# Will this change to a Trainium2 kernel pass its check?

The kernel runs 3 model parts in a row (glmedge, zamba, falcon3) on the 8 cores of one Trainium2 chip. It is written with Tile and Bass and kept as a source tree under src/, which a build step joins into one file. The check builds it, runs it in the instruction-level simulator with the race detector on, and compares the outputs with a reference. The source before the change passes.

## The change

~~~diff
--- a/src/common/consts.py
+++ b/src/common/consts.py
@@ -1,18 +1,17 @@
 from src.common.types import BF16, F32, OP
 PLAN = [
-    ("ident", "const", 0, [128, 128], BF16), ("identf", "const", 256, [128, 128], F32), ("tri", "const", 768, [128, 128], F32),
-    ("onesf", "const", 1280, [128, 128], F32), ("ones", "const", 1792, [128, 128], BF16), ("mask", "const", 2048, [128, 128], BF16),
+    ("ident", "const", 0, [128, 128], BF16), ("identf", "const", 256, [128, 128], F32), ("tri", "const", 768, [128, 128], BF16),
+    ("ones", "const", 1792, [128, 128], BF16), ("mask", "const", 2048, [128, 128], BF16),
     ("maskT", "const", 2304, [128, 128], BF16), ("perm", "const", 2560, [128, 128], BF16), ("pick", "const", 2816, [128, 8, 128], BF16),
     ("eps6", "const", 6112, [128, 1], F32), ("eps5", "const", 6144, [128, 1], F32),
 ]
-IDENT, PERM, TRI, MASKS, PICK, QM = 10, 12, 3, 5, 9, 10
+IDENT, PERM, TRI, MASKS, PICK, QM = 9, 11, 3, 5, 9, 10
 def emit(k):
     dve, pool, s, t = k.dve, k.pool, k.s, k.t
     done = lambda i: i.then_inc(s.const_dve, 1)
     made = lambda i: i.then_inc(s.const_pool, 1)
     made(pool.memset(t.identf[:], 0.0))
     done(dve.memset(t.ones[:], 1.0))
-    done(dve.memset(t.onesf[:], 1.0))
     done(dve.memset(t.mask[:], 0.0))
     done(dve.memset(t.maskT[:], 0.0))
     done(dve.memset(t.cosd[:], 1.0))
@@ -28,8 +27,8 @@
     to, of = (a[:, 0:64].rearrange("p (i two) -> p i two", two=2) for a in (t.perm, t.ident))
     done(dve.tensor_scalar(out=to[:, :, 0], in0=of[:, :, 1], scalar1=-1.0, scalar2=None, op0=OP.mult))
     done(dve.tensor_copy(to[:, :, 1], of[:, :, 0]))
-    pool.wait_ge(s.const_dve, 4)
-    made(pool.affine_select(out=t.tri[:], in_=t.onesf[:], compare_op=OP.is_ge, fill=0.0, base=0, pattern=[[1, 128]], channel_multiplier=-1))
+    pool.wait_ge(s.const_dve, 3)
+    made(pool.affine_select(out=t.tri[:], in_=t.ones[:], compare_op=OP.is_ge, fill=0.0, base=0, pattern=[[1, 128]], channel_multiplier=-1))
     made(pool.affine_select(out=t.mask[:], in_=t.mask[:], compare_op=OP.is_ge, fill=-1e30, base=0, pattern=[[-1, 128]], channel_multiplier=1))
     made(pool.affine_select(out=t.maskT[:], in_=t.maskT[:], compare_op=OP.is_ge, fill=-1e30, base=0, pattern=[[1, 128]], channel_multiplier=-1))
     made(pool.memset(t.pick[:], 0.0))
--- a/src/common/sems.py
+++ b/src/common/sems.py
@@ -8,9 +8,9 @@
     oproj_pe oproj_dve oproj_act ss_pe ss_dve
     ffn_pe ffn_dve ffn_act down_pe down_dve down_act add_pe x2_dve x2_act
     zc_dve zc_act zp_pe zu_dve dt_pe dt_dve dt_act run_pe run_dve run_tp run_act
-    cv_pe cv_act cv_dve lk_pe lk_act vd_pe vd_dve z_pe zs_dve z_dve z_act
+    cv_pe cv_act cv_dve lk_pe lk_act vd_pe vd_dve z_pe zs_dve z_dve z_act z_pool
     fd_pe fd_act fd_dve mx_pe gt_dve gt_act zo_pe zo_dve zo_act x3_dve
-    kt_pe kt_dve kt_act fx_dve fx_act fx_pool fx_pe x3_here fin_here
+    kt_pe kt_dve kt_act fx_dve fx_act fx_pe x3_here fin_here
     out_pe out_act y_sent yo_done sent told entered
     end_pe end_act end_dve end_pool
 """
--- a/src/falcon3/attend.py
+++ b/src/falcon3/attend.py
@@ -5,7 +5,7 @@
     t, s = k.t, k.s
     k.pe.wait_ge(s.const_pool, consts.QM)
     k.pe.wait_ge(s.kt_dve, 8)
-    k.pe.wait_ge(s.fx_dve, 10)
+    k.pe.wait_ge(s.fx_dve, 9)
     for i in range(4):
         for c in range(2):
             for n in range(4):
@@ -15,29 +15,29 @@
     t, s, ps = k.t, k.s, k.bank[1][:, 0:257]
     stat = [t.fstat[:, i:i + 1] for i in range(4)]
     k.dve.wait_ge(s.fx_pe, 3)
-    softmax.shift(k, ps, stat, config.SCALE, s.fx_dve, 10)
-    k.act.wait_ge(s.fx_dve, 12)
+    softmax.shift(k, ps, stat, config.SCALE, s.fx_dve, 9)
+    k.act.wait_ge(s.fx_dve, 11)
     softmax.exponent(k, t.fp[:, 0:257], ps, stat[1], stat[2], config.SCALE).then_inc(s.fx_act, 1)
-    k.dve.wait_ge(s.fx_act, 5)
-    softmax.divide(k, [(t.fp[:, 0:257], stat[3])], stat, s.fx_dve, 12)
+    k.dve.wait_ge(s.fx_act, 6)
+    softmax.divide(k, [(t.fp[:, 0:257], stat[3])], stat, s.fx_dve, 11)
 def turn(k):
     t, s = k.t, k.s
     half, row = k.bank[1].bitcast(BF16), k.bank[1][:, 128:256]
-    k.pe.wait_ge(s.fx_dve, 14)
+    k.pe.wait_ge(s.fx_dve, 13)
     for h in range(2):
         k.pe.transpose(half[:, h * 128:(h + 1) * 128], t.fp[:, h * 128:(h + 1) * 128], t.ident[:])
     k.pe.matmul(row, t.fp[:, 256:257].to_broadcast([128, 128]), t.ident[:], start=True, stop=True).then_inc(s.fx_pe, 1)
     k.dve.wait_ge(s.fx_pe, 4)
     k.dve.tensor_copy(t.fpT[:].rearrange("p h n j -> p (h n j)"), half[:, 0:256]).then_inc(s.fx_dve, 1)
     k.dve.tensor_copy(t.fpb[:].rearrange("p n j -> p (n j)"), row).then_inc(s.fx_dve, 1)
-    k.dve.wait_ge(s.fx_dve, 16)
+    k.dve.wait_ge(s.fx_dve, 15)
     wide = [128, 4, 4, 2]
     for c in range(2):
         k.dve.tensor_tensor(out=t.fnew[:, c], in0=t.fa[:, 6 + c, :].rearrange("p (n i) -> p n i", n=4).unsqueeze(3).to_broadcast(wide),
                             in1=t.fpb[:, :, 0:8].rearrange("p n (i g) -> p n i g", g=2), op=OP.mult).then_inc(s.fx_dve, 1)
 def mix(k):
     t, s, ps = k.t, k.s, k.bank[1]
-    k.pe.wait_ge(s.fx_dve, 16)
+    k.pe.wait_ge(s.fx_dve, 15)
     for i in range(2):
         k.pe.wait_ge(s.full[plan.V[i]], plan.FULL_V[i])
     for c in range(2):
@@ -47,7 +47,7 @@
                 last = k.pe.matmul(ps[:, 32 * c + 2 * b:32 * c + 2 * b + 2], cache[:, h, c * 128:(c + 1) * 128], t.fpT[:, h, b // 4, i:i + 2], start=h == 0, stop=h == 1)
     last.then_inc(s.fx_pe, 1)
     k.dve.wait_ge(s.fx_pe, 5)
-    k.dve.wait_ge(s.fx_dve, 18)
+    k.dve.wait_ge(s.fx_dve, 17)
     flat = lambda a: a.rearrange("p c n i g -> p (c n i g)")
     k.dve.tensor_tensor(out=t.fmT[:].rearrange("p c b g -> p (c b g)"), in0=flat(t.fnew[:]), in1=ps[:, 0:64], op=OP.add).then_inc(s.fx_dve, 1)
 
--- a/src/falcon3/final.py
+++ b/src/falcon3/final.py
@@ -6,11 +6,10 @@
     k.dve.wait_ge(s.fin_here, 16)
     for i in range(2):
         k.dve.tensor_tensor(out=t.fsum[:, i, :], in0=two(t.fin[:, 4 * i:4 * i + 2, :]), in1=two(t.fin[:, 4 * i + 2:4 * i + 4, :]), op=OP.add).then_inc(s.fx_dve, 1)
-    k.dve.wait_ge(s.fx_dve, 22)
+    k.dve.wait_ge(s.fx_dve, 21)
     a, b = (t.fsum[:, i, :].rearrange("p (h n i) -> p n h i", h=2, n=16) for i in range(2))
     k.dve.tensor_tensor(out=t.fy[:], in0=a, in1=b, op=OP.add).then_inc(s.fx_dve, 1)
-    k.pe.wait_ge(s.fx_dve, 23)
-    k.pe.wait_ge(s.z_dve, 3)
+    k.pe.wait_ge(s.fx_dve, 22)
     k.pe.wait_ge(s.fd_act, 12)
     for j, bank in enumerate(BANKS):
         ps = k.bank[bank].bitcast(BF16)
--- a/src/falcon3/oproj.py
+++ b/src/falcon3/oproj.py
@@ -3,7 +3,7 @@
 from src.falcon3 import config, plan
 def project(k):
     t, s, ps = k.t, k.s, k.bank[1]
-    k.pe.wait_ge(s.fx_dve, 19)
+    k.pe.wait_ge(s.fx_dve, 18)
     for i in range(2):
         k.pe.wait_ge(s.full[plan.O[i]], plan.FULL_O[i])
     for n in range(16):
@@ -12,7 +12,7 @@
     last.then_inc(s.fx_pe, 1)
     k.dve.wait_ge(s.fx_pe, 6)
     four = lambda a: a.rearrange("p (r m i) -> p r m i", r=8, m=2)
-    k.dve.scalar_tensor_tensor(out=four(t.part[:]), in0=t.xr[:, :, 64:96].rearrange("p r (m i) -> p r m i", m=2), scalar=config.SHARE, in1=four(ps[:, 0:256]), op0=OP.mult, op1=OP.add).then_inc(s.fx_dve, 1)
-    k.pool.wait_ge(s.fx_dve, 20)
+    k.dve.scalar_tensor_tensor(out=four(t.part[:]), in0=t.xr[:, :, 32:64].rearrange("p r (m i) -> p r m i", m=2), scalar=config.SHARE, in1=four(ps[:, 0:256]), op0=OP.mult, op1=OP.add).then_inc(s.fx_dve, 1)
+    k.pool.wait_ge(s.fx_dve, 19)
     exchange.to_all(k, t.fin[:], t.part[:], s.fin_here, s.sent)
 
--- a/src/falcon3/plan.py
+++ b/src/falcon3/plan.py
@@ -2,9 +2,9 @@
 S5, S4 = 5 * 8192, 4 * 8192
 PLAN = [
     ("kT", "keys", 0, [128, 16, 2, 258], BF16), ("qm", "keys", 16512, [128, 2, 4, 136], BF16), ("yo", "keys", 0, [32, 2048], BF16),
-    ("m_x3", "message", 16000, [128, 8, 96], BF16), ("xr", "message", 14464, [128, 8, 96], BF16),
+    ("m_x3", "message", 16000, [128, 8, 64], BF16), ("xr", "message", 14464, [128, 8, 64], BF16),
     ("fin", "weights", S4, [128, 8, 256], BF16),
-    ("sx", "weights", S5, [128, 2, 2, 16], BF16), ("rx", "weights", S5 + 3776, [128, 2, 2, 16], BF16), ("fsq", "weights", S5 + 128, [128, 2, 32], BF16), ("fss", "weights", S5 + 256, [128, 16], F32),
+    ("fsq", "weights", S5 + 3776, [128, 8, 2, 16], BF16),
     ("frs", "weights", S5 + 320, [128, 16], F32), ("fa", "weights", S5 + 384, [128, 8, 16], F32), ("ft", "weights", S5 + 896, [128, 2, 3, 16], F32),
     ("fp", "weights", S5 + 1280, [128, 258], BF16), ("fpT", "weights", S5 + 1824, [128, 2, 4, 32], BF16), ("fpb", "weights", S5 + 2336, [128, 4, 32], F32),
     ("fnew", "weights", S5 + 2848, [128, 2, 4, 4, 2], F32), ("fmT", "weights", S5 + 3104, [128, 2, 16, 2], BF16), ("fstat", "weights", S5 + 3232, [128, 4], F32),
--- a/src/falcon3/qkv.py
+++ b/src/falcon3/qkv.py
@@ -1,13 +1,17 @@
 from src.common import matmul, norm, stream, vectors
-from src.common.types import AF, AX, F32, OP
+from src.common.types import AF, OP
 from src.falcon3 import config, plan
-def statistics(k):
-    t, s = k.t, k.s
-    k.dve.wait_ge(s.x3_here, 16)
-    k.dve.tensor_reduce(out=t.fss[:], in_=t.xr[:, :, 32:64].bitcast(F32).rearrange("p r i -> p i r"), axis=AX.X, op=OP.add).then_inc(s.fx_dve, 1)
-    k.act.wait_ge(s.fx_dve, 3)
-    k.act.activation(t.frs[:], t.fss[:], AF.Ln, bias=norm.eps_tile(k, config.EPS)[:], scale=1.0 / config.FEATURES).then_inc(s.fx_act, 1)
-    k.act.wait_ge(s.fx_act, 3)
+def squares(k):
+    k.act.wait_ge(k.s.x3_here, 16)
+    k.act.activation(k.t.fsq[:].rearrange("p r m i -> p r (m i)"), k.t.xr[:, :, 32:64], AF.Square).then_inc(k.s.fx_act, 1)
+def _statistics(k):
+    t, s, ps = k.t, k.s, k.bank[5][:, 448:464]
+    k.pe.wait_ge(s.out_act, 4)
+    k.pe.wait_ge(s.fx_act, 3)
+    matmul.run(k, ps, [(t.ones[:], t.fsq[:, r, m, :]) for r in range(8) for m in range(2)]).then_inc(s.fx_pe, 1)
+    k.act.wait_ge(s.fx_pe, 1)
+    k.act.activation(t.frs[:], ps, AF.Ln, bias=norm.eps_tile(k, config.EPS)[:], scale=1.0 / config.FEATURES).then_inc(s.fx_act, 1)
+    k.act.wait_ge(s.fx_act, 4)
     k.act.activation(t.frs[:], t.frs[:], AF.Exp, scale=-0.5).then_inc(s.fx_act, 1)
 def _weights(k, name, c0, c):
     if name == "q":
@@ -25,19 +29,21 @@
     for i, (name, c0) in enumerate(config.BLOCKS):
         pairs = [(_weights(k, name, c0, c), t.xr[:, c // 2, c % 2 * 16:c % 2 * 16 + 16]) for c in range(16)]
         last = matmul.run(k, k.bank[1][:, 16 * i:16 * i + 16], pairs)
+        if i == 2:
+            _statistics(k)
     last.then_inc(s.fx_pe, 1)
 def rotate(k):
     t, s = k.t, k.s
     cos, sin = (t.vec[:, c:c + 1] for c in (vectors.COS, vectors.SIN))
     step = lambda i: i.then_inc(s.fx_dve, 1)
     k.dve.wait_ge(s.fx_pe, 2)
-    k.dve.wait_ge(s.fx_act, 4)
+    k.dve.wait_ge(s.fx_act, 5)
     step(k.dve.tensor_tensor(out=t.fa[:], in0=k.bank[1][:, 0:128].rearrange("p (n i) -> p n i", n=8), in1=t.frs[:].unsqueeze(1).to_broadcast([128, 8, 16]), op=OP.mult))
-    k.dve.wait_ge(s.fx_dve, 4)
+    k.dve.wait_ge(s.fx_dve, 3)
     lo, hi = t.fa[:, 0:3, :], t.fa[:, 3:6, :]
     step(k.dve.tensor_scalar(out=t.ft[:, 0], in0=hi, scalar1=sin, scalar2=None, op0=OP.mult))
     step(k.dve.tensor_scalar(out=t.ft[:, 1], in0=lo, scalar1=sin, scalar2=None, op0=OP.mult))
-    k.dve.wait_ge(s.fx_dve, 6)
+    k.dve.wait_ge(s.fx_dve, 5)
     k.dve.wait_ge(s.kt_act, 8)
     for c, (x, op) in enumerate(((lo, OP.subtract), (hi, OP.add))):
         q = t.qm[:, c].rearrange("p n (b s) -> p s (n b)", s=34)[:, 0:2, :]
--- a/src/falcon3/tokens.py
+++ b/src/falcon3/tokens.py
@@ -1,35 +1,17 @@
 from src.common import exchange, vectors
-from src.common.types import AF, F32, OP
+from src.common.types import OP
 def emit(k):
-    t, s, ps = k.t, k.s, k.bank[5][:, 448:480]
+    t, s = k.t, k.s
     tok = t.x3[:, :, 0:64].rearrange("p m (i two) -> p m i two", two=2)[:, :, :, 1]
-    halves = lambda a: a.rearrange("p m (h i) -> p m h i", h=2)
-    by_half = lambda a: a.rearrange("p h m i -> p m h i")
-    gain = t.vec[:, vectors.FA:vectors.FA + 2].unsqueeze(2).to_broadcast([128, 2, 32])
-    k.dve.wait_ge(s.z_pe, 3)
+    out, shape = t.m_x3[:].rearrange("p (d h) (w m i) -> p d h w m i", d=4, w=2, m=2), [128, 4, 2, 16]
+    half = lambda h: tok[:, :, 16 * h:16 * h + 16].unsqueeze(1).to_broadcast(shape)
+    gain = t.vec[:, vectors.FA:vectors.FA + 2].unsqueeze(1).unsqueeze(3).to_broadcast(shape)
     k.dve.wait_ge(s.x3_dve, 2)
-    k.dve.tensor_tensor(out=by_half(t.sx[:]), in0=halves(tok), in1=halves(gain), op=OP.mult).then_inc(s.fx_dve, 1)
-    k.act.wait_ge(s.z_pe, 3)
     k.act.wait_ge(s.x3_dve, 2)
-    k.act.activation(t.fsq[:], tok, AF.Square).then_inc(s.fx_act, 1)
-    k.pe.wait_ge(s.fx_act, 1)
-    k.pe.wait_ge(s.x3_dve, 2)
-    for m in range(2):
-        last = k.pe.matmul(ps, t.ones[:], t.fsq[:, m, :], start=m == 0, stop=m == 1)
-    last.then_inc(s.fx_pe, 1)
-    k.pool.wait_ge(s.x3_dve, 2)
-    k.pool.tensor_copy(by_half(t.rx[:]), halves(tok)).then_inc(s.fx_pool, 1)
-    out = t.m_x3[:].rearrange("p (d h) c -> p d h c", d=4)
-    four = lambda a, n: a.unsqueeze(1).to_broadcast([128, 4, 2, n])
-    flat = lambda a: a.rearrange("p h m i -> p h (m i)")
-    k.dve.wait_ge(s.fx_dve, 1)
-    k.dve.tensor_copy(out[:, :, :, 0:32], four(flat(t.sx[:]), 32)).then_inc(s.fx_dve, 1)
-    k.act.wait_ge(s.fx_pe, 1)
-    k.act.copy(out[:, :, :, 32:64].bitcast(F32), four(ps.rearrange("p (h i) -> p h i", h=2), 16)).then_inc(s.fx_act, 1)
-    k.pool.wait_ge(s.fx_pool, 1)
-    k.pool.tensor_copy(out[:, :, :, 64:96], four(flat(t.rx[:]), 32)).then_inc(s.fx_pool, 1)
+    for h in range(2):
+        k.dve.tensor_tensor(out=out[:, :, h, 0], in0=half(h), in1=gain, op=OP.mult).then_inc(s.fx_dve, 1)
+        k.act.copy(out[:, :, h, 1], half(h)).then_inc(s.fx_act, 1)
     k.pool.wait_ge(s.fx_dve, 2)
     k.pool.wait_ge(s.fx_act, 2)
-    k.pool.wait_ge(s.fx_pool, 2)
     exchange.to_each(k, t.xr[:], t.m_x3[:], s.x3_here, s.sent)
 
--- a/src/schedule.py
+++ b/src/schedule.py
@@ -68,73 +68,74 @@
     project.spread(k, 2)
     project.scale(k, 2)
     project.gate_scale(k, 1)
+    for part in range(2):
+        project.gate(k, 2, part)
     down.store(k, 2)
     dt.run(k)
+    project.gate_scale(k, 2)
     for i in range(4):
         conv.convolve(k, i)
+        if i:
+            project.gate_tanh(k, i - 1)
     dt.turn(k)
     for i in range(4, 6):
         conv.convolve(k, i)
+    k.act.preload_act_table_set(norm.TABLE)
     link.products(k)
 def zamba_back(k):
     turn = lambda *which: [keys.turn(k, i) for i in which]
+    project.gate_silu(k, 0)
     for g in range(2):
         scan.fade(k, 0, g, 0)
-    for r in range(3):
-        link.values(k, r)
-    project.gate_silu(k, 0)
-    for part in range(2):
-        project.gate(k, 2, part)
-    scan.mix(k, 0, 0)
-    scan.mix(k, 0, 1)
-    project.gate_scale(k, 2)
+    link.values(k, 0)
+    scan.fade(k, 1, 0, 0)
+    for g in range(2):
+        scan.mix(k, 0, g)
     gate.emit(k, 0)
-    for r in range(2):
-        scan.fade(k, 1, 0, r)
-        turn(r)
+    link.values(k, 1)
+    scan.fade(k, 1, 0, 1)
     zoproj.project(k, 0, FRONT)
     gate.sums(k, 0)
     zoproj.project(k, 0, REAR)
+    project.gate_silu(k, 1)
+    link.values(k, 2)
+    for r in range(2):
+        scan.fade(k, 1, 1, r)
+    for g in range(2):
+        scan.mix(k, 1, g)
+    gate.emit(k, 1)
+    turn(0, 1, 2, 3)
     for b in range(3):
         outputs.arrived(k, 0, b)
-    for r in range(2):
-        scan.fade(k, 1, 1, r)
-        turn(2 + r)
-    project.gate_silu(k, 1)
-    project.gate_silu(k, 2)
-    k.act.preload_act_table_set(norm.TABLE)
-    scan.mix(k, 1, 0)
-    scan.mix(k, 1, 1)
-    gate.emit(k, 1)
-    turn(4, 5, 6, 7, 8, 9, 10, 11)
+    zoproj.project(k, 1, FRONT)
+    gate.sums(k, 1)
     zoproj.add(k, 0)
     tokens.emit(k)
-    zoproj.project(k, 1, FRONT)
+    zoproj.project(k, 1, REAR)
+    project.gate_silu(k, 2)
     for r in range(3):
         scan.fade(k, 2, 0, r)
-        turn(12 + r)
-    turn(15)
-    gate.sums(k, 1)
-    zoproj.project(k, 1, REAR)
-    fqkv.statistics(k)
+        turn(4 + 2 * r, 5 + 2 * r)
+    zoproj.store(k, 0)
+    turn(10, 11, 12, 13, 14, 15)
+    fqkv.squares(k)
     fqkv.project(k)
-    fqkv.rotate(k)
-    zoproj.store(k, 0)
     scan.mix(k, 2, 0)
     scan.fade(k, 2, 1, 0)
+    fqkv.rotate(k)
+    scan.fade(k, 2, 1, 1)
     attend.scores(k)
     attend.weigh(k)
-    for r in (1, 2):
-        scan.fade(k, 2, 1, r)
+    scan.fade(k, 2, 1, 2)
+    attend.turn(k)
     scan.mix(k, 2, 1)
+    attend.mix(k)
     gate.emit(k, 2)
-    attend.turn(k)
-    attend.mix(k)
     zoproj.project(k, 2, FRONT)
     gate.sums(k, 2)
-    outputs.arrived(k, 1, 0)
     zoproj.project(k, 2, REAR)
     foproj.project(k)
+    outputs.arrived(k, 1, 0)
     zoproj.add(k, 1)
     zoproj.store(k, 1)
     zoproj.add(k, 2)
--- a/src/zamba/conv.py
+++ b/src/zamba/conv.py
@@ -4,8 +4,8 @@
     t, s = k.t, k.s
     k.pe.wait_ge(s.zu_dve, 6)
     k.pe.wait_ge(s.ss_dve, 6)
-    if i == 1:
-        k.pe.wait_ge(s.zs_dve, 2)
+    if i < 2:
+        k.pe.wait_ge(s.zs_dve, 2 + i)
     if i < 2:
         q = slice(64 * i, 64 * i + 64)
         ps = k.bank[6 + i][0:64, 0:384]
--- a/src/zamba/dt.py
+++ b/src/zamba/dt.py
@@ -26,16 +26,21 @@
     k.dve.wait_ge(s.dt_dve, 4)
     k.dve.wait_ge(s.zc_act, 1)
     k.dve.scalar_tensor_tensor(out=t.da[:], in0=t.dt[:], scalar=-1.0, in1=t.ea[:].unsqueeze(1).to_broadcast([128, 3, 8]), op0=OP.mult, op1=OP.mult).then_inc(s.dt_dve, 1)
+    for i, (out, one, other) in enumerate(((t.dp[:, :, 0], t.da, None), (t.dr[:], t.da, t.dp[:, :, 0]), (t.dp[:, :, 1], t.dr, None), (t.dp[:, :, 2], t.dr, t.dp[:, :, 1]))):
+        k.dve.wait_ge(s.dt_dve, 5 + i)
+        ins = k.dve.tensor_copy(out, one[:]) if other is None else k.dve.tensor_tensor(out=out, in0=one[:], in1=other, op=OP.subtract)
+        ins.then_inc(s.dt_dve, 1)
     k.dve.tensor_scalar(out=t.dh[:], in0=t.dt[:], scalar1=config.HALF, scalar2=None, op0=OP.mult).then_inc(s.dt_dve, 1)
 def run(k):
     t, s, ps = k.t, k.s, k.bank[4]
-    k.pe.wait_ge(s.dt_dve, 5)
+    k.pe.wait_ge(s.dt_dve, 9)
     for b in range(3):
-        for r in range(b + 1):
-            last = k.pe.matmul(ps[:, 32 + 8 * b:40 + 8 * b], t.tri[:] if r == b else t.onesf[:], t.da[:, r, :], start=r == 0, stop=r == b)
+        pairs = [(t.tri[:] if r == b else t.ones[:], t.dp[:, r, i]) for r in range(b + 1) for i in range(3)]
+        last = matmul.run(k, ps[:, 32 + 8 * b:40 + 8 * b], pairs)
     last.then_inc(s.run_pe, 1)
     sums, parts = ps[:, 32:56].rearrange("p (b h) -> p b h", b=3), t.split[:, 0]
     k.dve.wait_ge(s.run_pe, 1)
+    k.dve.wait_ge(s.dt_dve, 10)
     k.dve.tensor_copy(parts[:, :, 0:8], sums).then_inc(s.run_dve, 1)
     k.dve.wait_ge(s.run_dve, 1)
     k.dve.tensor_tensor(out=t.dr[:], in0=sums, in1=parts[:, :, 0:8], op=OP.subtract).then_inc(s.run_dve, 1)
--- a/src/zamba/gate.py
+++ b/src/zamba/gate.py
@@ -2,27 +2,17 @@
 from src.common.types import AF, F32, OP
 from src.zamba import config
 def emit(k, b):
-    t, s, cols = k.t, k.s, slice(b * 128, (b + 1) * 128)
-    four = lambda a: a.rearrange("p (j t) -> p j t", j=4)
-    wide = lambda a: a.unsqueeze(2).to_broadcast([128, 4, 128])
-    k.dve.wait_ge(s.zc_dve, 26)
-    k.dve.wait_ge(s.cv_pe, 6)
-    k.dve.wait_ge(s.gt_dve, 4 * b)
-    k.dve.tensor_tensor(out=four(t.skipv[:]), in0=t.uT[:, :, cols], in1=wide(t.skip[:]), op=OP.mult).then_inc(s.gt_dve, 1)
+    t, s = k.t, k.s
     k.dve.wait_ge(s.mx_pe, 2 * b + 2)
-    k.dve.wait_ge(s.gt_dve, 4 * b + 1)
-    k.dve.tensor_tensor(out=t.ga[:], in0=k.bank[4][:], in1=t.skipv[:], op=OP.add).then_inc(s.gt_dve, 1)
-    k.dve.wait_ge(s.gt_dve, 4 * b + 2)
-    k.dve.wait_ge(s.z_dve, b + 1)
-    k.dve.wait_ge(s.gt_act, b)
-    k.dve.tensor_tensor(out=t.gg[:], in0=t.ga[:], in1=t.sz[:, b % 2, :], op=OP.mult).then_inc(s.gt_dve, 1)
-    k.dve.wait_ge(s.gt_dve, 4 * b + 3)
+    k.dve.wait_ge(s.z_pool, b + 1)
     if b == 0:
         k.dve.wait_ge(s.sent, 16 * 9)
     elif b == 2:
         k.dve.wait_ge(s.zo_pe, 4)
-    k.dve.tensor_tensor(out=t.mg[:, b % 2], in0=four(t.gg[:]), in1=wide(t.go[:]), op=OP.mult).then_inc(s.gt_dve, 1)
-    k.act.wait_ge(s.gt_dve, 4 * b + 3)
+    k.dve.tensor_tensor(out=t.mg[:, b % 2].rearrange("p j t -> p (j t)"), in0=k.bank[4][:], in1=t.zg[:, b, :], op=OP.mult).then_inc(s.gt_dve, 1)
+    k.dve.wait_ge(s.gt_act, b)
+    k.dve.tensor_tensor(out=t.gg[:], in0=k.bank[4][:], in1=t.zs[:, b, :], op=OP.mult).then_inc(s.gt_dve, 1)
+    k.act.wait_ge(s.gt_dve, 2 * b + 2)
     k.act.wait_ge(s.ss_pe, 6 + b)
     k.act.activation(t.gq[:].rearrange("p j t -> p (j t)"), t.gg[:], AF.Square, scale=config.HALF).then_inc(s.gt_act, 1)
 def sums(k, b):
@@ -31,11 +21,10 @@
     if b == 0:
         k.pe.wait_ge(s.bc_act, 9)
         k.pe.wait_ge(s.out_act, 3)
+    elif b == 1:
+        k.pe.wait_ge(s.ss_dve, 7)
     else:
-        k.pe.wait_ge(s.bc_act, 10)
-        k.pe.wait_ge(s.x3_dve, 1)
-        k.pe.wait_ge(s.fx_act, 2)
-        k.pe.wait_ge(s.out_act, 2 + b)
+        k.pe.wait_ge(s.fx_act, 4)
     norm.partial(k, k.t.gq[:], ps)
     k.dve.wait_ge(s.ss_pe, 7 + b)
     k.dve.wait_ge(s.part_sent[(3 + b) % 2], 16 * ((3 + b) // 2))
--- a/src/zamba/link.py
+++ b/src/zamba/link.py
@@ -17,7 +17,7 @@
         last = k.pe.transpose(half[:, b * 128:(b + 1) * 128], t.uT[:, b, r * 128:(r + 1) * 128], t.ident[:])
     last.then_inc(s.vd_pe, 1)
     k.dve.wait_ge(s.vd_pe, r + 1)
-    k.dve.wait_ge(s.dt_dve, 6)
+    k.dve.wait_ge(s.dt_dve, 10)
     k.dve.tensor_tensor(out=t.vd[:, r, :].rearrange("p (h e) -> p h e", e=64), in0=half[:, 0:512].rearrange("p (h e) -> p h e", e=64),
                         in1=t.dh[:, r, :].unsqueeze(2).to_broadcast([128, 8, 64]), op=OP.mult).then_inc(s.vd_dve, 1)
 
--- a/src/zamba/oproj.py
+++ b/src/zamba/oproj.py
@@ -7,8 +7,7 @@
         for i in range(2):
             k.pe.wait_ge(s.full[plan.O[i]], plan.FULL_O[i])
         k.pe.wait_ge(s.lk_act, 3)
-    k.pe.wait_ge(s.gt_dve, 4 * b + 4)
-    k.pe.wait_ge(s.zs_dve, 3)
+    k.pe.wait_ge(s.gt_dve, 2 * b + 1)
     weights = lambda j: stream.view(k, plan.O[j // 2], 2, 2048)[:, j % 2, :]
     partial.groups(k, 3 + b, b, span, (6, 7), weights, [t.mg[:, b % 2, j, :] for j in range(4)], (s.zo_pe, s.zo_act, s.zo_dve))
     if span[-1] < 3:
@@ -24,8 +23,7 @@
     k.act.wait_ge(s.recv[exchange.ZPART][b], 16)
     norm.gathered(k, 9 + b, exchange.sums(k, exchange.ZPART, b), config.INNER, config.EPS)
     k.pe.wait_ge(s.recv[exchange.ZPART][b], 16)
-    k.pe.wait_ge(s.ss_dve, (7, 9, 9)[b])
-    k.pe.wait_ge(s.out_act, 3 + b)
+    k.pe.wait_ge(*((s.ss_dve, 8), (s.ss_dve, 9), (s.out_act, 5))[b])
     partial.add(k, exchange.ZPART, b, ps[:, 0:256])
     norm.spread(k, 9 + b, 5, 27 + 3 * b, first=256)
     k.dve.wait_ge(s.bc_act, 10 + b)
@@ -35,7 +33,6 @@
     k.dve.tensor_tensor(out=t.x3[:, :, cols], in0=t.zy[:], in1=t.x2[:, :, cols], op=OP.add).then_inc(s.x3_dve, 1)
 def store(k, b):
     k.pe.wait_ge(k.s.x3_dve, 2 * b + 2)
-    k.pe.wait_ge(k.s.ss_dve, (8, 9, 9)[b])
     outputs.turn(k, 1, b, k.t.x3, k.bank[5][:])
     outputs.send(k, 1, b)
 
--- a/src/zamba/plan.py
+++ b/src/zamba/plan.py
@@ -1,8 +1,7 @@
 from src.common.types import BF16, F32
 PLAN = [
-    ("diag", "scratch", 0, [128, 5, 4, 128], BF16), ("sz", "scratch", 2048, [128, 2, 512], BF16),
-    ("zs", "gather", 20576, [128, 2, 512], BF16),
-    ("skipv", "scratch", 4096, [128, 512], BF16),
+    ("diag", "scratch", 0, [128, 5, 4, 128], BF16), ("zs", "gather", 20576, [128, 3, 512], BF16),
+    ("dp", "scratch", 21248, [128, 3, 3, 8], BF16), ("dskip", "scratch", 22016, [128, 4, 128], BF16), ("zg", "scratch", 24064, [128, 3, 512], BF16),
     ("u", "scratch", 5120, [128, 5, 388], BF16), ("pz", "scratch", 5120, [128, 4, 512], BF16),
     ("uT", "scratch", 9216, [128, 4, 384], BF16), ("pg", "scratch", 12288, [64, 2, 384], BF16), ("link", "scratch", 13824, [128, 3, 384], BF16),
     ("vd", "scratch", 16128, [128, 3, 512], BF16), ("ez", "scratch", 19200, [128, 2, 512], BF16),
@@ -10,7 +9,7 @@
     ("zy", "state", 3072, [128, 2, 128], F32), ("nrun", "state", 4096, [128, 384], BF16), ("th", "state", 4864, [128, 512], BF16),
     ("dx", "state", 5888, [128, 3, 8], F32), ("dl", "state", 5984, [128, 3, 8], F32), ("dt", "state", 6080, [128, 3, 8], F32),
     ("dh", "state", 6176, [128, 3, 8], F32), ("da", "state", 6272, [128, 3, 8], F32), ("dr", "state", 6368, [128, 3, 8], F32),
-    ("split", "state", 6464, [128, 2, 3, 24], BF16), ("ea", "state", 6752, [128, 8], F32), ("skip", "state", 6784, [128, 4], BF16),
+    ("split", "state", 6464, [128, 2, 3, 24], BF16), ("ea", "state", 6752, [128, 8], F32), ("skip", "state", 6784, [128, 4], F32),
     ("go", "state", 6816, [128, 4], BF16), ("run", "state", 6848, [128, 384], BF16),
     ("mg", "message", 0, [128, 2, 4, 128], BF16),
     ("x3", "message", 12928, [128, 2, 384], BF16),
--- a/src/zamba/prep.py
+++ b/src/zamba/prep.py
@@ -22,6 +22,9 @@
         rows = slice(64 * i, 64 * i + 64)
         made(k.dve.tensor_scalar(out=t.skip[rows, :], in0=heads[rows, :, i], scalar1=config.HALF, scalar2=None, op0=OP.mult))
     made(k.dve.tensor_scalar(out=t.go[:], in0=t.vec[:, vectors.GO:vectors.GO + 4], scalar1=config.HALF, scalar2=None, op0=OP.mult))
+    k.dve.wait_ge(s.zc_dve, 25)
+    for j in range(4):
+        made(k.dve.tensor_scalar(out=t.dskip[:, j, :], in0=t.ident[:], scalar1=t.skip[:, j:j + 1], scalar2=None, op0=OP.mult))
     k.act.wait_ge(s.x2_dve, 7)
     k.act.activation(t.ea[:], t.heads[:, 1, :], AF.Exp).then_inc(s.zc_act, 1)
 
--- a/src/zamba/project.py
+++ b/src/zamba/project.py
@@ -1,6 +1,7 @@
 from src.common import exchange, matmul, norm, stream
 from src.common.types import AF, OP
 from src.zamba import config, plan
+GATE = (7, 6, 7)
 def _weights(k, slots, c, cols):
     return stream.view(k, slots[c // 8], 8, 512)[:, c % 8, cols]
 def _x(k, c, b):
@@ -44,32 +45,28 @@
         if b == 0:
             for i in range(2):
                 k.pe.wait_ge(s.full[plan.Z[i]], plan.FULL_Z[i])
-        k.pe.wait_ge(s.x2_dve, 4)
-        k.pe.wait_ge(s.ss_dve, 5)
-        k.pe.wait_ge(s.zs_dve, b)
-        if b == 2:
-            k.pe.wait_ge(s.lk_act, 3)
+        k.pe.wait_ge(s.x2_dve, (4, 7, 4)[b])
+        k.pe.wait_ge(s.ss_dve, (5, 6, 5)[b])
+        k.pe.wait_ge(s.zs_dve, b // 2)
     for j in (2 * part, 2 * part + 1):
-        last = matmul.run(k, k.bank[7][:, j * 128:(j + 1) * 128], [(_weights(k, plan.Z, c, slice(j * 128, j * 128 + 128)), _x(k, c, b)) for c in range(16)])
+        last = matmul.run(k, k.bank[GATE[b]][:, j * 128:(j + 1) * 128], [(_weights(k, plan.Z, c, slice(j * 128, j * 128 + 128)), _x(k, c, b)) for c in range(16)])
     if part:
         last.then_inc(s.z_pe, 1)
+def _four(a):
+    return a.rearrange("p (j t) -> p j t", j=4)
 def gate_scale(k, b):
     t, s = k.t, k.s
     k.dve.wait_ge(s.z_pe, b + 1)
     k.dve.wait_ge(s.x2_dve, 9)
-    if b == 2:
-        k.dve.wait_ge(s.z_dve, 1)
-    k.dve.tensor_tensor(out=t.zs[:, b % 2, :].rearrange("p (j t) -> p j t", j=4), in0=k.bank[7].rearrange("p (j t) -> p j t", j=4),
-                        in1=t.bc[:, b, :].unsqueeze(1).to_broadcast([128, 4, 128]), op=OP.mult).then_inc(s.zs_dve, 1)
+    k.dve.tensor_tensor(out=_four(t.zs[:, b, :]), in0=_four(k.bank[GATE[b]]), in1=t.bc[:, b, :].unsqueeze(1).to_broadcast([128, 4, 128]), op=OP.mult).then_inc(s.zs_dve, 1)
+def gate_tanh(k, b):
+    k.act.wait_ge(k.s.zs_dve, b + 1)
+    k.act.activation(k.t.zg[:, b, :], k.t.zs[:, b, :], AF.Tanh, scale=config.HALF).then_inc(k.s.z_act, 1)
 def gate_silu(k, b):
     t, s = k.t, k.s
-    k.act.wait_ge(s.zs_dve, b + 1)
-    k.act.wait_ge(s.cv_dve, 6)
-    k.act.wait_ge(s.z_dve, b)
-    k.act.activation(t.th[:], t.zs[:, b % 2, :], AF.Tanh, scale=config.HALF).then_inc(s.z_act, 1)
     k.dve.wait_ge(s.z_act, b + 1)
-    k.dve.wait_ge(s.cv_pe, 6)
-    if b == 2:
-        k.dve.wait_ge(s.gt_dve, 3)
-    k.dve.scalar_tensor_tensor(out=t.sz[:, b % 2, :], in0=t.th[:], scalar=1.0, in1=t.zs[:, b % 2, :], op0=OP.add, op1=OP.mult).then_inc(s.z_dve, 1)
+    k.dve.scalar_tensor_tensor(out=t.zs[:, b, :], in0=t.zg[:, b, :], scalar=1.0, in1=t.zs[:, b, :], op0=OP.add, op1=OP.mult).then_inc(s.z_dve, 1)
+    k.pool.wait_ge(s.z_dve, b + 1)
+    k.pool.wait_ge(s.zc_dve, 26)
+    k.pool.tensor_tensor(out=_four(t.zg[:, b, :]), in0=_four(t.zs[:, b, :]), in1=t.go[:].unsqueeze(2).to_broadcast([128, 4, 128]), op=OP.mult).then_inc(s.z_pool, 1)
 
--- a/src/zamba/scan.py
+++ b/src/zamba/scan.py
@@ -36,14 +36,17 @@
 def mix(k, b, g):
     t, s = k.t, k.s
     if g == 0:
-        k.pe.wait_ge(s.vd_dve, 3)
-        if b > 0:
-            k.pe.wait_ge(s.gt_dve, 4 * b - 2)
+        k.pe.wait_ge(s.zc_dve, 30)
+        k.pe.wait_ge(s.cv_dve, 6)
+        k.pe.wait_ge(s.vd_dve, b + 1)
+        k.pe.wait_ge(s.gt_dve, 2 * b)
+        for j in range(4):
+            k.pe.matmul(k.bank[4][:, j * 128:(j + 1) * 128], t.dskip[:, j, :], t.uT[:, j, b * 128:(b + 1) * 128], start=j == 0, stop=False)
     k.pe.wait_ge(s.fd_dve, tile(b, g, b) + 1)
     for i in range(4):
         h = 4 * g + i
         out = k.bank[4][64 * (h % 2):64 * (h % 2) + 64, h // 2 * 128:h // 2 * 128 + 128]
         for r in range(b + 1):
-            last = k.pe.matmul(out, t.vd[:, r, h * 64:(h + 1) * 64], t.pz[:, tile(b, g, r) % 4, i * 128:(i + 1) * 128], start=r == 0, stop=r == b)
+            last = k.pe.matmul(out, t.vd[:, r, h * 64:(h + 1) * 64], t.pz[:, tile(b, g, r) % 4, i * 128:(i + 1) * 128], start=False, stop=h >= 6 and r == b)
     last.then_inc(s.mx_pe, 1)
 
~~~

## Review

The diff moves link.values, the gates and the mixes among each other in zamba_back, while PSUM banks 4 to 7 are reused by them. Which functions of src/ name a PSUM bank by number, as the bank expressions in the diff do, and so may share one with gate, values, mix or _statistics?

~~~text
$ grep -rnE 'bank\[|BANKS|\(6, 7\)' src
src/common/clock.py:6:        k.pe.matmul(k.bank[bank][:, 0:128], k.t.ones[:], k.t.ones[:], start=True, stop=True)
src/common/norm.py:20:    t, s, ps = k.t, k.s, k.bank[bank][:, first:first + 128 * count]
src/common/partial.py:7:        ps, before = k.bank[banks[i % len(banks)]], i - len(banks)
src/zamba/link.py:6:    places = [k.bank[6][:, 0:384], k.bank[7][:, 0:256], k.bank[7][:, 256:384]]
src/zamba/link.py:13:    t, s, half = k.t, k.s, k.bank[(0, 1, 4)[r]].bitcast(BF16)
src/zamba/project.py:21:        matmul.run(k, k.bank[b % 2][:, j * 128:(j + 1) * 128], [(_weights(k, plan.V, c, slice(j * 128, j * 128 + 128)), _x(k, c, b)) for c in range(16)])
src/zamba/project.py:24:        matmul.run(k, k.bank[2 + b % 2][:, 0:128], [(w[:, c, :], _x(k, c, b)) for c in range(16)]).then_inc(s.zp_pe, 1)
src/zamba/project.py:39:    k.dve.tensor_tensor(out=t.u[:, 0:4, cols], in0=k.bank[b % 2][:].rearrange("p (j t) -> p j t", j=4), in1=t.bc[:, b, :].unsqueeze(1).to_broadcast([128, 4, 128]), op=OP.mult).then_inc(s.zu_dve, 1)
src/zamba/project.py:40:    k.dve.tensor_tensor(out=t.u[:, 4, cols], in0=k.bank[2 + b % 2][:, 0:128], in1=t.bc[:, b, :], op=OP.mult).then_inc(s.zu_dve, 1)
src/zamba/project.py:53:        last = matmul.run(k, k.bank[7][:, j * 128:(j + 1) * 128], [(_weights(k, plan.Z, c, slice(j * 128, j * 128 + 128)), _x(k, c, b)) for c in range(16)])
src/zamba/project.py:62:    k.dve.tensor_tensor(out=t.zs[:, b % 2, :].rearrange("p (j t) -> p j t", j=4), in0=k.bank[7].rearrange("p (j t) -> p j t", j=4),
src/zamba/dt.py:11:    matmul.run(k, k.bank[4][:, 8 * b:8 * b + 8], pairs).then_inc(s.dt_pe, 1)
src/zamba/dt.py:17:        k.dve.scalar_tensor_tensor(out=t.dx[:, b, :], in0=k.bank[4][:, 8 * b:8 * b + 8], scalar=t.rs[:, 6 + b:7 + b], in1=t.heads[:, 0, :], op0=OP.mult, op1=OP.add).then_inc(s.dt_dve, 1)
src/zamba/dt.py:31:    t, s, ps = k.t, k.s, k.bank[4]
src/zamba/dt.py:49:    t, s, half = k.t, k.s, k.bank[4][:].bitcast(BF16)
src/zamba/gate.py:14:    k.dve.tensor_tensor(out=t.ga[:], in0=k.bank[4][:], in1=t.skipv[:], op=OP.add).then_inc(s.gt_dve, 1)
src/zamba/gate.py:29:    s, ps = k.s, k.bank[5][:, 384 + b:385 + b]
src/zamba/plan.py:18:PG, V, Z, O = 2, (1, 3), (4, 5), (6, 7)
src/zamba/conv.py:11:        ps = k.bank[6 + i][0:64, 0:384]
src/zamba/conv.py:14:        ps = k.bank[i - 2][:, 0:384]
src/zamba/scan.py:10:    ps, cols, row = k.bank[2 + q % 2], slice(b * 128, b * 128 + 128), slice(r * 128, r * 128 + 128)
src/zamba/scan.py:45:        out = k.bank[4][64 * (h % 2):64 * (h % 2) + 64, h // 2 * 128:h // 2 * 128 + 128]
src/zamba/oproj.py:13:    partial.groups(k, 3 + b, b, span, (6, 7), weights, [t.mg[:, b % 2, j, :] for j in range(4)], (s.zo_pe, s.zo_act, s.zo_dve))
src/zamba/oproj.py:23:    t, s, cols, ps = k.t, k.s, slice(b * 128, (b + 1) * 128), k.bank[5]
src/zamba/oproj.py:39:    outputs.turn(k, 1, b, k.t.x3, k.bank[5][:])
src/glmedge/down.py:22:    t, s, cols, ps = k.t, k.s, slice(b * 128, (b + 1) * 128), k.bank[6 + b % 2]
src/glmedge/down.py:37:    s, ps = k.s, k.bank[6 + b % 2]
src/glmedge/down.py:50:    outputs.turn(k, 0, b, k.t.x2, k.bank[5][:])
src/glmedge/attention.py:11:        ps, u = k.bank[6 + h], 2 * b + h
src/glmedge/attention.py:22:        softmax.exponent(k, t.p[:, u, :n], k.bank[6 + u % 2][:, :n], t.stat[:, 1, u:u + 1], t.stat[:, 2, u:u + 1], config.SCALE).then_inc(s.att_act, 1)
src/glmedge/attention.py:29:    t, s, half = k.t, k.s, k.bank[0][:].bitcast(BF16)
src/glmedge/attention.py:40:    t, s, ps = k.t, k.s, k.bank[1]
src/glmedge/ffn.py:5:BANKS = ((4, 6), (7, 3), (0, 1), (4, 6), (7, 3), (4, 6))
src/glmedge/ffn.py:36:        last = matmul.run(k, k.bank[BANKS[f][half]][:, j * 128:(j + 1) * 128], pairs, first, end)
src/glmedge/ffn.py:51:        of = blocks(k.bank[BANKS[f][half]][:, 0:384], 3)
src/glmedge/qkv.py:6:    t, s, ps = k.t, k.s, k.bank[2 + b % 2]
src/glmedge/qkv.py:30:    t, s, ps = k.t, k.s, k.bank[4]
src/glmedge/qkv.py:48:    k.act.activation(k.t.v[:, b, :], k.bank[2 + b % 2][:, 384:512], AF.Copy, scale=k.t.rs[:, b:b + 1]).then_inc(k.s.v_act, 1)
src/glmedge/prep.py:4:BANKS = (0, 1, 6, 7)
src/glmedge/prep.py:25:        n, half = 4 * b + g, k.bank[BANKS[g]][:].bitcast(BF16)
(57 lines in all)
~~~

The list shows link.py line 13 gives values the banks 0, 1 and 4 by r, and scan.py line 45 makes mix write bank 4; the diff now puts values 2 between mix of block 0 and mix of block 1. In link.py, from that line: which waits do the PE transposes and the DVE product of values carry?

~~~text
$ cat -n src/zamba/link.py | sed -n '1,24p'
1	from src.common.types import AF, BF16, OP
2	from src.zamba import config
3	def products(k):
4	    t, s = k.t, k.s
5	    k.pe.wait_ge(s.cv_dve, 2)
6	    places = [k.bank[6][:, 0:384], k.bank[7][:, 0:256], k.bank[7][:, 256:384]]
7	    for r in range(3):
8	        k.pe.matmul(places[r], t.pg[:, 0, r * 128:(r + 1) * 128], t.pg[:, 1, r * 128:], start=True, stop=True).then_inc(s.lk_pe, 1)
9	    for r in range(3):
10	        k.act.wait_ge(s.lk_pe, (1, 3, 3)[r])
11	        k.act.activation(t.link[:, r, r * 128:], places[r], AF.Copy, scale=config.HALF * config.HALF).then_inc(s.lk_act, 1)
12	def values(k, r):
13	    t, s, half = k.t, k.s, k.bank[(0, 1, 4)[r]].bitcast(BF16)
14	    k.pe.wait_ge(s.cv_dve, 6)
15	    k.pe.wait_ge(s.run_act, 2)
16	    for b in range(4):
17	        last = k.pe.transpose(half[:, b * 128:(b + 1) * 128], t.uT[:, b, r * 128:(r + 1) * 128], t.ident[:])
18	    last.then_inc(s.vd_pe, 1)
19	    k.dve.wait_ge(s.vd_pe, r + 1)
20	    k.dve.wait_ge(s.dt_dve, 6)
21	    k.dve.tensor_tensor(out=t.vd[:, r, :].rearrange("p (h e) -> p h e", e=64), in0=half[:, 0:512].rearrange("p (h e) -> p h e", e=64),
22	                        in1=t.dh[:, r, :].unsqueeze(2).to_broadcast([128, 8, 64]), op=OP.mult).then_inc(s.vd_dve, 1)
~~~

The bank list names scan.py lines 10 and 45 as users of banks 2, 3 and 4, and the diff lowers the vd_dve wait of mix from 3 to b + 1. In scan.py, what does the PE part of fade wait for ahead of mix?

~~~text
$ cat -n src/zamba/scan.py | sed -n '1,50p'
1	from src.common import consts
2	from src.common.types import AF, OP
3	def tile(b, g, r):
4	    return (b + 1) * (b + g) + r
5	def group_of(q):
6	    b = 0 if q < 2 else 1 if q < 6 else 2
7	    return 2 * b + (q - b * (b + 1)) // (b + 1)
8	def fade(k, b, g, r):
9	    t, s, q = k.t, k.s, tile(b, g, r)
10	    ps, cols, row = k.bank[2 + q % 2], slice(b * 128, b * 128 + 128), slice(r * 128, r * 128 + 128)
11	    if q == 0:
12	        k.pe.wait_ge(s.run_act, 2)
13	        k.pe.wait_ge(s.const_pool, consts.PICK)
14	    if q < 2:
15	        k.pe.wait_ge(s.cv_dve, 5 + q)
16	    else:
17	        k.pe.wait_ge(s.fd_act, q - 1)
18	    for i in range(4):
19	        pick, out = t.pick[:, 4 * g + i, :], ps[:, i * 128:(i + 1) * 128]
20	        k.pe.matmul(out, pick, t.run[:, cols], start=True, stop=False)
21	        last = k.pe.matmul(out, t.nrun[:, row], pick, start=False, stop=r < b)
22	        if r == b:
23	            last = k.pe.matmul(out, t.ident[:], t.maskT[:], start=False, stop=True)
24	    last.then_inc(s.fd_pe, 1)
25	    k.act.wait_ge(s.fd_pe, q + 1)
26	    k.act.wait_ge(s.fd_dve, max(q - 1, 0))
27	    k.act.activation(t.ez[:, q % 2, :], ps[:], AF.Exp).then_inc(s.fd_act, 1)
28	    k.dve.wait_ge(s.fd_act, q + 1)
29	    k.dve.wait_ge(s.lk_act, 3)
30	    if q < 4:
31	        k.dve.wait_ge(s.cv_pe, 6)
32	    else:
33	        k.dve.wait_ge(s.mx_pe, group_of(q - 4) + 1)
34	    k.dve.tensor_tensor(out=t.pz[:, q % 4, :].rearrange("p (i t) -> p i t", i=4), in0=t.ez[:, q % 2, :].rearrange("p (i t) -> p i t", i=4),
35	                        in1=t.link[:, r, cols].unsqueeze(1).to_broadcast([128, 4, 128]), op=OP.mult).then_inc(s.fd_dve, 1)
36	def mix(k, b, g):
37	    t, s = k.t, k.s
38	    if g == 0:
39	        k.pe.wait_ge(s.vd_dve, 3)
40	        if b > 0:
41	            k.pe.wait_ge(s.gt_dve, 4 * b - 2)
42	    k.pe.wait_ge(s.fd_dve, tile(b, g, b) + 1)
43	    for i in range(4):
44	        h = 4 * g + i
45	        out = k.bank[4][64 * (h % 2):64 * (h % 2) + 64, h // 2 * 128:h // 2 * 128 + 128]
46	        for r in range(b + 1):
47	            last = k.pe.matmul(out, t.vd[:, r, h * 64:(h + 1) * 64], t.pz[:, tile(b, g, r) % 4, i * 128:(i + 1) * 128], start=r == 0, stop=r == b)
48	    last.then_inc(s.mx_pe, 1)
~~~

Link.py lines 14-15 wait on cv_dve and run_act; lines 19-20 hold the DVE. Scan.py's fade PE waits on fd_act q - 1 for q >= 2, and on cv_dve 5 + q below that. The hazards are: in bank 4, the read of values 2 against the skip matmuls of mix 1; the start flags of bank 4; the sharing of bank 5; the bytes of zs, dp, dskip and zg; the removed tiles; and the recounted semaphores. Which tiles and sizes do scratch, gather, state and message have?

~~~text
$ grep -rnE '"(scratch|gather|state|message)"' src
src/common/norm.py:4:    ("ss", "state", 13824, [128, 12], F32), ("rs", "state", 13888, [128, 12], F32), ("eight", "state", 13952, [128, 8], F32),
src/common/norm.py:5:    ("bc", "state", 9216, [128, 6, 128], F32),
src/common/outputs.py:3:PLAN = [("nat", "state", 12288, [128, 3, 256], BF16)]
src/common/arena.py:16:    "const": (CONST, STATE), "state": (STATE, MESSAGE), "message": (MESSAGE, GATHER), "gather": (GATHER, WEIGHTS),
src/common/arena.py:17:    "weights": (WEIGHTS, KEYS), "keys": (KEYS, SCRATCH), "scratch": (SCRATCH, END),
src/common/stream.py:6:    ("late", "gather", exchange.SPARE, [128, SLOT_BYTES // 2], BF16),
src/common/vectors.py:6:    ("wdtn", "scratch", 22016, [16, 1024], BF16), ("cosn", "const", 5664, [128, 3, 32], BF16), ("sinn", "const", 5856, [128, 3, 32], BF16), ("xown", "state", 12288, [128, 3, 256], BF16),
src/common/exchange.py:10:    ("g_mix", "gather", 0, [128, 3, 8, 256], BF16), ("g_x2", "gather", 0, [128, 3, 8, 258], BF16),
src/common/exchange.py:11:    ("g_x1", "gather", 12384, [128, 3, 8, 258], BF16), ("g_part", "gather", 24768, [128, 3, 8, 258], BF16),
src/common/exchange.py:12:    ("m_mix", "message", 0, [128, 3, 256], BF16), ("m_x1", "message", 1536, [128, 3, 258], BF16),
src/common/exchange.py:13:    ("m_x2", "message", 3104, [128, 3, 258], BF16), ("m_part", "message", 4672, [128, 2, 8, 258], BF16),
src/zamba/plan.py:3:    ("diag", "scratch", 0, [128, 5, 4, 128], BF16), ("sz", "scratch", 2048, [128, 2, 512], BF16),
src/zamba/plan.py:4:    ("zs", "gather", 20576, [128, 2, 512], BF16),
src/zamba/plan.py:5:    ("skipv", "scratch", 4096, [128, 512], BF16),
src/zamba/plan.py:6:    ("u", "scratch", 5120, [128, 5, 388], BF16), ("pz", "scratch", 5120, [128, 4, 512], BF16),
src/zamba/plan.py:7:    ("uT", "scratch", 9216, [128, 4, 384], BF16), ("pg", "scratch", 12288, [64, 2, 384], BF16), ("link", "scratch", 13824, [128, 3, 384], BF16),
src/zamba/plan.py:8:    ("vd", "scratch", 16128, [128, 3, 512], BF16), ("ez", "scratch", 19200, [128, 2, 512], BF16),
src/zamba/plan.py:9:    ("ga", "state", 0, [128, 512], BF16), ("gg", "state", 1024, [128, 512], BF16), ("gq", "state", 2048, [128, 4, 128], BF16),
src/zamba/plan.py:10:    ("zy", "state", 3072, [128, 2, 128], F32), ("nrun", "state", 4096, [128, 384], BF16), ("th", "state", 4864, [128, 512], BF16),
src/zamba/plan.py:11:    ("dx", "state", 5888, [128, 3, 8], F32), ("dl", "state", 5984, [128, 3, 8], F32), ("dt", "state", 6080, [128, 3, 8], F32),
src/zamba/plan.py:12:    ("dh", "state", 6176, [128, 3, 8], F32), ("da", "state", 6272, [128, 3, 8], F32), ("dr", "state", 6368, [128, 3, 8], F32),
src/zamba/plan.py:13:    ("split", "state", 6464, [128, 2, 3, 24], BF16), ("ea", "state", 6752, [128, 8], F32), ("skip", "state", 6784, [128, 4], BF16),
src/zamba/plan.py:14:    ("go", "state", 6816, [128, 4], BF16), ("run", "state", 6848, [128, 384], BF16),
src/zamba/plan.py:15:    ("mg", "message", 0, [128, 2, 4, 128], BF16),
src/zamba/plan.py:16:    ("x3", "message", 12928, [128, 2, 384], BF16),
src/glmedge/plan.py:3:    ("x", "gather", 12384, [128, 3, 2048], BF16), ("xg", "gather", 24768, [128, 16, 384], BF16),
src/glmedge/plan.py:4:    ("xT", "state", 0, [128, 2, 384], BF16), ("x1", "state", 4608, [128, 2, 384], F32),
src/glmedge/plan.py:5:    ("x2", "state", 7680, [128, 2, 384], BF16), ("hid", "message", 12928, [128, 6, 384], BF16),
src/glmedge/plan.py:8:    ("tables", "scratch", 0, [128, 2, 384], F32), ("raw", "scratch", 3072, [128, 2, 3, 128], BF16),
src/glmedge/plan.py:9:    ("ra", "scratch", 5632, [128, 3, 128], F32), ("rb", "scratch", 7168, [128, 3, 128], F32), ("rot", "scratch", 8704, [128, 3, 384], BF16),
src/glmedge/plan.py:10:    ("v", "scratch", 11008, [128, 3, 128], BF16),
src/glmedge/plan.py:11:    ("gs", "scratch", 0, [128, 2, 768], F32), ("silu", "scratch", 12800, [128, 3, 768], F32),
src/glmedge/plan.py:12:    ("sq", "scratch", 11776, [128, 2, 2, 128], BF16),
src/falcon3/plan.py:5:    ("m_x3", "message", 16000, [128, 8, 96], BF16), ("xr", "message", 14464, [128, 8, 96], BF16),
~~~

The list gave wdtn at 22016 with 2048 bytes, the address where the diff puts dskip, and a late slot in gather, where zs lies too; the diff puts zg at 24064 in scratch. What are the arena limits, the late slot's place and size and the readers of wdtn, and is there any remaining user of removed onesf, fx_pool, skipv, sz, sx, rx and fss?

~~~text
$ grep -rnE '\b(END|SCRATCH|SPARE|SLOT_BYTES|wdtn|fx_pool|onesf|skipv|fss)\b|t\.(sz|sx|rx|tri|skip|th)\b' src
src/common/arena.py:7:FIRST, END = 16512, 229344
src/common/arena.py:13:KEYS = WEIGHTS + stream.LATE * stream.SLOT_BYTES
src/common/arena.py:14:SCRATCH = KEYS + 18720
src/common/arena.py:17:    "weights": (WEIGHTS, KEYS), "keys": (KEYS, SCRATCH), "scratch": (SCRATCH, END),
src/common/stream.py:3:SLOTS, SLOT_BYTES, LATE = 12, 8192, 11
src/common/stream.py:5:    ("weights", "weights", 0, [128, LATE, SLOT_BYTES // 2], BF16),
src/common/stream.py:6:    ("late", "gather", exchange.SPARE, [128, SLOT_BYTES // 2], BF16),
src/common/consts.py:4:    ("onesf", "const", 1280, [128, 128], F32), ("ones", "const", 1792, [128, 128], BF16), ("mask", "const", 2048, [128, 128], BF16),
src/common/consts.py:15:    done(dve.memset(t.onesf[:], 1.0))
src/common/consts.py:32:    made(pool.affine_select(out=t.tri[:], in_=t.onesf[:], compare_op=OP.is_ge, fill=0.0, base=0, pattern=[[1, 128]], channel_multiplier=-1))
src/common/vectors.py:6:    ("wdtn", "scratch", 22016, [16, 1024], BF16), ("cosn", "const", 5664, [128, 3, 32], BF16), ("sinn", "const", 5856, [128, 3, 32], BF16), ("xown", "state", 12288, [128, 3, 256], BF16),
src/common/vectors.py:32:    put(t.wdtn[:], ins["zamba_w_dt"].rearrange("(k p) c -> k (p c)", k=16))
src/common/vectors.py:38:    of = k.t.wdtn[:].rearrange("k (p c) -> k c p", c=8)
src/common/exchange.py:7:SPARE = 12384
src/common/sems.py:13:    kt_pe kt_dve kt_act fx_dve fx_act fx_pool fx_pe x3_here fin_here
src/zamba/project.py:69:    k.act.activation(t.th[:], t.zs[:, b % 2, :], AF.Tanh, scale=config.HALF).then_inc(s.z_act, 1)
src/zamba/project.py:74:    k.dve.scalar_tensor_tensor(out=t.sz[:, b % 2, :], in0=t.th[:], scalar=1.0, in1=t.zs[:, b % 2, :], op0=OP.add, op1=OP.mult).then_inc(s.z_dve, 1)
src/zamba/dt.py:35:            last = k.pe.matmul(ps[:, 32 + 8 * b:40 + 8 * b], t.tri[:] if r == b else t.onesf[:], t.da[:, r, :], start=r == 0, stop=r == b)
src/zamba/gate.py:11:    k.dve.tensor_tensor(out=four(t.skipv[:]), in0=t.uT[:, :, cols], in1=wide(t.skip[:]), op=OP.mult).then_inc(s.gt_dve, 1)
src/zamba/gate.py:14:    k.dve.tensor_tensor(out=t.ga[:], in0=k.bank[4][:], in1=t.skipv[:], op=OP.add).then_inc(s.gt_dve, 1)
src/zamba/gate.py:18:    k.dve.tensor_tensor(out=t.gg[:], in0=t.ga[:], in1=t.sz[:, b % 2, :], op=OP.mult).then_inc(s.gt_dve, 1)
src/zamba/plan.py:5:    ("skipv", "scratch", 4096, [128, 512], BF16),
src/zamba/conv.py:19:    th = (t.th, t.ga)[i % 2][0:ps.shape[0], 0:384]
src/zamba/prep.py:23:        made(k.dve.tensor_scalar(out=t.skip[rows, :], in0=heads[rows, :, i], scalar1=config.HALF, scalar2=None, op0=OP.mult))
src/falcon3/tokens.py:11:    k.dve.tensor_tensor(out=by_half(t.sx[:]), in0=halves(tok), in1=halves(gain), op=OP.mult).then_inc(s.fx_dve, 1)
src/falcon3/tokens.py:21:    k.pool.tensor_copy(by_half(t.rx[:]), halves(tok)).then_inc(s.fx_pool, 1)
src/falcon3/tokens.py:26:    k.dve.tensor_copy(out[:, :, :, 0:32], four(flat(t.sx[:]), 32)).then_inc(s.fx_dve, 1)
src/falcon3/tokens.py:29:    k.pool.wait_ge(s.fx_pool, 1)
src/falcon3/tokens.py:30:    k.pool.tensor_copy(out[:, :, :, 64:96], four(flat(t.rx[:]), 32)).then_inc(s.fx_pool, 1)
src/falcon3/tokens.py:33:    k.pool.wait_ge(s.fx_pool, 2)
src/falcon3/plan.py:7:    ("sx", "weights", S5, [128, 2, 2, 16], BF16), ("rx", "weights", S5 + 3776, [128, 2, 2, 16], BF16), ("fsq", "weights", S5 + 128, [128, 2, 32], BF16), ("fss", "weights", S5 + 256, [128, 16], F32),
src/falcon3/qkv.py:7:    k.dve.tensor_reduce(out=t.fss[:], in_=t.xr[:, :, 32:64].bitcast(F32).rearrange("p r i -> p i r"), axis=AX.X, op=OP.add).then_inc(s.fx_dve, 1)
src/falcon3/qkv.py:9:    k.act.activation(t.frs[:], t.fss[:], AF.Ln, bias=norm.eps_tile(k, config.EPS)[:], scale=1.0 / config.FEATURES).then_inc(s.fx_act, 1)
~~~

Nothing left in src/ outside the changed files uses the removed tiles; arena.py line 7 gives END 229344, line 14 puts SCRATCH at KEYS + 18720; wdtn is read at vectors.py line 38. Which region starts does arena.py give, and what holds zg, ending at 24064 + 3072 = 27136 bytes in scratch, to fit before END?

~~~text
$ cat -n src/common/arena.py | sed -n '1,40p'
1	from types import SimpleNamespace
2	from src.common.types import BF16, F32
3	from src.common import consts, exchange, norm, outputs, stream, vectors
4	from src.falcon3 import plan as falcon3
5	from src.glmedge import plan as glmedge
6	from src.zamba import plan as zamba
7	FIRST, END = 16512, 229344
8	CONST = FIRST
9	STATE = CONST + 7168
10	MESSAGE = STATE + 14080
11	GATHER = MESSAGE + 17536
12	WEIGHTS = GATHER + exchange.BYTES
13	KEYS = WEIGHTS + stream.LATE * stream.SLOT_BYTES
14	SCRATCH = KEYS + 18720
15	REGIONS = {
16	    "const": (CONST, STATE), "state": (STATE, MESSAGE), "message": (MESSAGE, GATHER), "gather": (GATHER, WEIGHTS),
17	    "weights": (WEIGHTS, KEYS), "keys": (KEYS, SCRATCH), "scratch": (SCRATCH, END),
18	}
19	def place(nc):
20	    tensors, placed = SimpleNamespace(), []
21	    for plan in (consts.PLAN, vectors.PLAN, norm.PLAN, exchange.PLAN, stream.PLAN, outputs.PLAN, glmedge.PLAN, zamba.PLAN, falcon3.PLAN):
22	        for name, region, first, shape, dtype in plan:
23	            low, high = REGIONS[region]
24	            size = 2 if dtype == BF16 else 4
25	            for n in shape[1:]:
26	                size *= n
27	            assert low + first + size <= high, (name, low + first + size - high)
28	            tensor = nc.alloc_sbuf_tensor_at(name, shape, dtype, offset=low + first)
29	            setattr(tensors, name, tensor)
30	            placed.append(tensor)
31	    return tensors, placed
32	def banks(nc):
33	    psum = nc.alloc_psum_tensor("psum", [128, 8, 512], F32)
34	    return psum, [psum[:, i, :] for i in range(8)]
~~~

Arena.py line 27 asserts the fit; with END minus the region terms scratch likely has room for zg up to 27136, pending exchange.BYTES, which was not printed. Around the schedule hunk, what stands ahead on PE and DVE: where are gate 1 and down.add of block 2 emitted, given the new x2_dve 7 and ss_dve 6 waits?

~~~text
$ cat -n src/schedule.py | sed -n '22,82p'
22	    vectors.angles(k)
23	    stream.emit(k, [q])
24	    small = vectors.load(k)
25	    for load in (o, gate):
26	        stream.emit(k, [load])
27	        next(small)
28	    vectors.taps(k)
29	    k.pid = k.sp.partition_id()
30	    for kind, b in ((exchange.MIX, 0), (exchange.MIX, 1), (exchange.X1, 0), (exchange.MIX, 2), (exchange.X1, 1)):
31	        k.sp.wait_ge(k.s.recv[kind][b], 16)
32	    for layer_loads in (loads.late, zloads.pair, zloads.early, floads.keys, zloads.last, floads.loads, floads.last):
33	        stream.emit(k, layer_loads(k))
34	    k.act.preload_act_table_set(norm.TABLE)
35	    exchange.enter(k)
36	    consts.emit(k)
37	    prep.gain(k)
38	def zamba_front(k):
39	    project.statistics(k, 0)
40	    project.project(k, 0, 0)
41	    down.hand_over(k, 1)
42	    project.project(k, 0, 1)
43	    dt.project(k, 0)
44	    project.spread(k, 0)
45	    project.scale(k, 0)
46	    project.gate(k, 0, 0)
47	    down.add(k, 2)
48	    down.tell(k)
49	    project.gate(k, 0, 1)
50	    down.hand_over(k, 2)
51	    for b in range(2):
52	        down.store(k, b)
53	    project.statistics(k, 1)
54	    for part in range(2):
55	        project.project(k, 1, part)
56	    dt.project(k, 1)
57	    project.spread(k, 1)
58	    project.scale(k, 1)
59	    zprep.factors(k)
60	    project.gate_scale(k, 0)
61	    for part in range(2):
62	        project.gate(k, 1, part)
63	    project.statistics(k, 2)
64	    for part in range(2):
65	        project.project(k, 2, part)
66	    dt.project(k, 2)
67	    dt.softplus(k)
68	    project.spread(k, 2)
69	    project.scale(k, 2)
70	    project.gate_scale(k, 1)
71	    down.store(k, 2)
72	    dt.run(k)
73	    for i in range(4):
74	        conv.convolve(k, i)
75	    dt.turn(k)
76	    for i in range(4, 6):
77	        conv.convolve(k, i)
78	    link.products(k)
79	def zamba_back(k):
80	    turn = lambda *which: [keys.turn(k, i) for i in which]
81	    for g in range(2):
82	        scan.fade(k, 0, g, 0)
~~~

The other side is the increments of x2_dve and ss_dve and the use of banks 6 and 7 in down.py lines 22 to 50, which the bank list named. In that file, at which count is bank 6 of block 2 drained, and does any step of it wait on a gate?

~~~text
$ cat -n src/glmedge/down.py | sed -n '1,54p'
1	from src.common import exchange, norm, outputs, partial, stream, vectors
2	from src.common.types import AF, OP
3	from src.glmedge import ffn, plan
4	def project(k, b, span):
5	    t, s = k.t, k.s
6	    if (b, span[0]) == (0, 0):
7	        for i in range(3):
8	            k.pe.wait_ge(s.full[plan.WD[i]], plan.FULL_WD[i])
9	        k.pe.wait_ge(s.att_pt, 3)
10	        k.pe.wait_ge(s.att_mix, 3)
11	        k.pe.wait_ge(s.ss_dve, 3)
12	    if span[0] == 0:
13	        k.pe.wait_ge(s.ffn_dve, ffn.READY[b])
14	    weights = lambda j: stream.view(k, plan.WD[j // 2], 2, 2048)[:, j % 2, :]
15	    features = [t.hid[:, j, b * 128:(b + 1) * 128] for j in range(6)]
16	    partial.groups(k, b, b, span, (0, 1, 2), weights, features, (s.down_pe, s.down_act, s.down_dve))
17	    if span[-1] == 3:
18	        k.pool.wait_ge(s.down_act, 2 * b + 2)
19	        k.pool.wait_ge(s.down_dve, 2 * b + 2)
20	        exchange.send(k, exchange.PART, b, t.m_part[:, b % 2, :, 0:256], s.part_sent[b % 2])
21	def add(k, b):
22	    t, s, cols, ps = k.t, k.s, slice(b * 128, (b + 1) * 128), k.bank[6 + b % 2]
23	    k.pe.wait_ge(s.recv[exchange.PART][b], 16)
24	    k.pe.wait_ge(s.ffn_dve, ffn.read(5, 1))
25	    if b == 2:
26	        k.pe.wait_ge(s.ss_dve, 4)
27	    partial.add(k, exchange.PART, b, ps[:, 0:256]).then_inc(s.add_pe, 1)
28	    k.dve.wait_ge(s.add_pe, b + 1)
29	    k.dve.tensor_tensor(out=t.x2[:, :, cols], in0=ps[:, 0:256].rearrange("p (m t) -> p m t", m=2), in1=t.x1[:, :, cols], op=OP.add).then_inc(s.x2_dve, 1)
30	    k.dve.wait_ge(s.x2_dve, 3 * b + 1)
31	    for m in range(2):
32	        k.dve.tensor_scalar(out=t.m_x2[:, b, m * 128:(m + 1) * 128], in0=t.x2[:, m, cols], scalar1=t.vec[:, vectors.ZA + m:vectors.ZA + m + 1], scalar2=None, op0=OP.mult).then_inc(s.x2_dve, 1)
33	    k.act.wait_ge(s.x2_dve, 3 * b + 1)
34	    k.act.wait_ge(s.ss_pe, (2, 3, 4)[b])
35	    k.act.activation(t.sq[:, b % 2], t.x2[:, :, cols], AF.Square).then_inc(s.x2_act, 1)
36	def hand_over(k, b):
37	    s, ps = k.s, k.bank[6 + b % 2]
38	    k.pe.wait_ge(s.x2_act, b + 1)
39	    norm.partial(k, k.t.sq[:, b % 2], ps[:, 256:257])
40	    norm.attach(k, 4 + b, ps[:, 256:257], k.t.m_x2[:, b, 256:])
41	    if b == 0:
42	        k.pool.wait_ge(s.credit[0], 16)
43	    k.pool.wait_ge(s.ss_dve, 4 + b)
44	    k.pool.wait_ge(s.x2_dve, 3 * b + 3)
45	    exchange.send(k, exchange.X2, b, k.t.m_x2[:, b, :], s.sent)
46	def store(k, b):
47	    k.pe.wait_ge(k.s.bc_act, (7, 7, 9)[b])
48	    k.pe.wait_ge(k.s.out_act, b)
49	    k.pe.wait_ge(k.s.x2_dve, 3 * b + 1)
50	    outputs.turn(k, 0, b, k.t.x2, k.bank[5][:])
51	    k.pool.wait_ge(k.s.recv[exchange.X2][2], 16)
52	    outputs.send(k, 0, b)
53	def tell(k):
54	    k.pool.wait_ge(k.s.add_pe, 3)
~~~

Schedule.py lines 47-62 put down.add and hand_over of block 2 ahead of gate 1, and down.py lines 29 and 43 give counts that fit x2_dve 7 and ss_dve 6; nothing of gate 1 stands before them, while gate 0 does, at lines 46 and 49. Open: mix starts only j = 0 of bank 4. What does lib say a start flag does to the rest of the bank?

~~~text
$ grep -rnE 'zero.?region|pending.?zero|accumulation.?group|start_tensor|has_written' lib/concourse
(library or docs, not printed)
~~~

Lib pointed to kernels/einsum.py lines 600 and 718; mix's start on j = 0 likely serves all four column blocks. Also open is bank 4 between values 2 and mix 1. By what does the race detector count two accesses as ordered, semaphores or simulated time, and does it cover PSUM?

~~~text
$ grep -rnE 'happens.?before|vector.?clock|race.?detect|RaceDetect|detect_race' docs
(library or docs, not printed)
~~~

The docs grep pointed to memories/02-psum.md lines 189 and 206: the detector covers PSUM and counts unordered accesses of two engines by bank and quadrant; ordering by simulated time was not settled. On that page, does PE writing bank 4 while DVE may read it count?

~~~text
$ cat -n docs/trainium-docs/memories/02-psum.md | sed -n '180,216p'
(library or docs, not printed)
~~~

The ordering of values 2 before mix 1 turns on who waits for vd_dve, the count of link.py line 22, and on gt_dve and fd_act, two more counts PE awaits there. Among the uses in src/ of vd_dve and fd_act, with vd_pe, mx_pe and gt_act, does any wait other than that of mix make PE await vd_dve 3?

~~~text
$ grep -rnE 's\.(vd_dve|vd_pe|fd_act|mx_pe|gt_act)\b' src
src/zamba/link.py:18:    last.then_inc(s.vd_pe, 1)
src/zamba/link.py:19:    k.dve.wait_ge(s.vd_pe, r + 1)
src/zamba/link.py:22:                        in1=t.dh[:, r, :].unsqueeze(2).to_broadcast([128, 8, 64]), op=OP.mult).then_inc(s.vd_dve, 1)
src/zamba/gate.py:12:    k.dve.wait_ge(s.mx_pe, 2 * b + 2)
src/zamba/gate.py:17:    k.dve.wait_ge(s.gt_act, b)
src/zamba/gate.py:27:    k.act.activation(t.gq[:].rearrange("p j t -> p (j t)"), t.gg[:], AF.Square, scale=config.HALF).then_inc(s.gt_act, 1)
src/zamba/gate.py:30:    k.pe.wait_ge(s.gt_act, b + 1)
src/zamba/scan.py:17:        k.pe.wait_ge(s.fd_act, q - 1)
src/zamba/scan.py:27:    k.act.activation(t.ez[:, q % 2, :], ps[:], AF.Exp).then_inc(s.fd_act, 1)
src/zamba/scan.py:28:    k.dve.wait_ge(s.fd_act, q + 1)
src/zamba/scan.py:33:        k.dve.wait_ge(s.mx_pe, group_of(q - 4) + 1)
src/zamba/scan.py:39:        k.pe.wait_ge(s.vd_dve, 3)
src/zamba/scan.py:48:    last.then_inc(s.mx_pe, 1)
src/falcon3/final.py:14:    k.pe.wait_ge(s.fd_act, 12)
src/falcon3/keys.py:8:        k.pe.wait_ge(s.vd_dve, 2)
~~~

The grep answered: scan.py line 39 and keys.py line 8 are the only waits on vd_dve; the diff makes the first b + 1, and keys.turn stands after mix 1. Page 02-psum.md showed unordered engines in one bank and quadrant are reported. Does the check report PE in mix 1 against DVE in values 2?

## Verdict

1. The change emits link.values 2 between gate.emit 0 and mix of block 1, and lowers the vd_dve wait of mix from 3 to b + 1. 2. link.py line 13 puts values 2 in bank 4; lines 19-22 make DVE read it and raise vd_dve to 3. Mix also writes bank 4 (scan.py line 45). 3. Before, scan.py line 39 awaited vd_dve 3. Now mix 1 awaits zc_dve 30, cv_dve 6, vd_dve 2 and gt_dve 2, then writes bank 4 with dskip, before its fd_dve wait. 4. Between, PE runs fades q = 4 and 5, which await fd_act 3 and 4 (scan.py line 17): exponents up to q = 3, emitted before values 2. None follows the DVE read. The risk that weighs most fires: a data race in bank 4. 5. Values 2 overwriting bank 4 after gate.emit 0 is ordered: gate.sums 0 awaits gt_act 1 (gate.py line 30), behind gt_dve 2 in the diff. 6. Bank 6 for gate 1: down.py lines 29 and 43 fit x2_dve 7 and ss_dve 6; conv awaits zs_dve 2 and 3. 7. The removed tiles have no other users. Open: exchange.BYTES for zg's fit, wdtn under dskip, bank 5 sharing, start flags beyond j = 0; each likely holds.

Forecast: data race.

## The check

~~~text
tile_stack_glmedge_zamba_falcon3.py: 46 modules, 1636 lines
E   concourse.bass_interp.WorkerRaceCondition: Worker process crashed during simulation: 1 (exit code 1), 2 (exit code 1), 3 (exit code 1), 4 (exit code 1), 5 (exit code 1), 6 (exit code 1), 7 (exit code 1), 8 (exit code 1)
E   Worker 1 raised bass_rust.PsumBankConflict: PSUM bank conflict (core 0): DVE READ(psum) and the earlier PE WRITE(psum) both use PSUM bank 4, partitions 0-31, and nothing orders them: the earlier instruction is PE instruction #2116 and engine DVE is only synchronized with PE instructions through #2092. Two engines may not access one 2048-byte PSUM bank within the same 32-partition quadrant at the same time, reads included and whether or not their bytes overlap (here partitions 0-127 on PE and 0-127 on DVE): the bank is one single-ported RAM per partition and the hardware does not arbitrate. On trn2 the NEFF runs to completion and NRT reports TRAINIUM_NC_ERROR_TYPE_PSUM_COLLISION (NRT_EXEC_COMPLETED_WITH_ERR, code 1004), a colliding read can return corrupted data and a colliding Activation or DVE write is mostly dropped; measured for every pairing of a PE write, an Activation read or write and a DVE read or write in one block, clean across quadrants and across banks. Order the two with a semaphore wait, or put them on different banks. (neuron-cc's scheduler fences such pairs, in a 
E   Prior Instruction I-3322 :  PE Matmult out=[dt.float32@psum_set+2432:[[4096, 128], [1, 128]]] in=[dt.bfloat16@timed_kernel/uT_157_set+1280:[[1536, 128], [1, 128]], dt.bfloat16@timed_kernel/dskip_153_set+384:[[512, 128], [1, 128]]] start_tensor_calc=False stop_tensor_calc=False tile_size=(128, 128) tile_position=(0, 0)  layer=timed_kernel
E   Current Instruction I-3278 : DVE TensorTensor wait:S[dt_dve]>=10 out=[dt.bfloat16@timed_kernel/vd_160_set+1024:[[1536, 128], [1, 512]]] in=[dt.bfloat16@psum_set+4096:[[8192, 128], [1, 512]], dt.float32@timed_kernel/dh_171_set+16:[[24, 128], [1, 8], [0, 64]]] op=AluOpType.mult  update:S[vd_dve]++1 layer=timed_kernel
E   Prior WRITE AP: PhysicalAccessPattern(ap=[[4096, 128], [1, 128]], offset=2432, dtype=dt.float32, dynamic_ap_info=None, memref='psum', memsetref='psum_set', shape_register=None, bass_ap=None)
E   Current READ AP: PhysicalAccessPattern(ap=[[8192, 128], [1, 512]], offset=4096, dtype=dt.bfloat16, dynamic_ap_info=None, memref='psum', memsetref='psum_set', shape_register=None, bass_ap=None)
E   Prior Instruction Traceback:
E     File "test_sim_stack_glmedge_zamba_falcon3.py", line 1161, in test_tile_stack_glmedge_zamba_falcon3
E       _rtest()
E     File "test_sim_stack_glmedge_zamba_falcon3.py", line 867, in test_tile_stack_glmedge_zamba_falcon3
E       _ret = tile_stack_glmedge_zamba_falcon3_kernel(tc, ins, outs)
E     File "src/main.py:16, in tile_stack_glmedge_zamba_falcon3_kernel
E       schedule__run(tc, ins, outs)
E     File "src/schedule.py:153, in schedule__run
E       schedule__zamba_back(k)
E     File "src/schedule.py:105, in schedule__zamba_back
E       zamba_scan__mix(k, 1, g)
E     File "src/zamba/scan.py:44, in zamba_scan__mix
E       k.pe.matmul(k.bank[4][:, j * 128:(j + 1) * 128], t.dskip[:, j, :], t.uT[:, j, b * 128:(b + 1) * 128], start=j == 0, stop=False)
E   Current Instruction Traceback:
E     File "test_sim_stack_glmedge_zamba_falcon3.py", line 1161, in test_tile_stack_glmedge_zamba_falcon3
E       _rtest()
E     File "test_sim_stack_glmedge_zamba_falcon3.py", line 867, in test_tile_stack_glmedge_zamba_falcon3
E       _ret = tile_stack_glmedge_zamba_falcon3_kernel(tc, ins, outs)
E     File "src/main.py:16, in tile_stack_glmedge_zamba_falcon3_kernel
E       schedule__run(tc, ins, outs)
E     File "src/schedule.py:153, in schedule__run
E       schedule__zamba_back(k)
E     File "src/schedule.py:101, in schedule__zamba_back
E       zamba_link__values(k, 2)
E     File "src/zamba/link.py:21, in zamba_link__values
E       k.dve.tensor_tensor(out=t.vd[:, r, :].rearrange("p (h e) -> p h e", e=64), in0=half[:, 0:512].rearrange("p (h e) -> p h e", e=64),
E   (The other workers' errors are in this exception's `raised`, and on stderr.)
1 failed
~~~

## Finding the cause

The run reported PsumBankConflict in bank 4 on core 0: DVE of values 2 (link.py line 21) against PE of mix 1 (scan.py line 44), as traced. In the changed mix in scan.py, which exact wait on vd_dve stands ahead of the skip matmuls?

~~~text
$ cat -n src/zamba/scan.py | sed -n '34,54p'
34	    k.dve.tensor_tensor(out=t.pz[:, q % 4, :].rearrange("p (i t) -> p i t", i=4), in0=t.ez[:, q % 2, :].rearrange("p (i t) -> p i t", i=4),
35	                        in1=t.link[:, r, cols].unsqueeze(1).to_broadcast([128, 4, 128]), op=OP.mult).then_inc(s.fd_dve, 1)
36	def mix(k, b, g):
37	    t, s = k.t, k.s
38	    if g == 0:
39	        k.pe.wait_ge(s.zc_dve, 30)
40	        k.pe.wait_ge(s.cv_dve, 6)
41	        k.pe.wait_ge(s.vd_dve, b + 1)
42	        k.pe.wait_ge(s.gt_dve, 2 * b)
43	        for j in range(4):
44	            k.pe.matmul(k.bank[4][:, j * 128:(j + 1) * 128], t.dskip[:, j, :], t.uT[:, j, b * 128:(b + 1) * 128], start=j == 0, stop=False)
45	    k.pe.wait_ge(s.fd_dve, tile(b, g, b) + 1)
46	    for i in range(4):
47	        h = 4 * g + i
48	        out = k.bank[4][64 * (h % 2):64 * (h % 2) + 64, h // 2 * 128:h // 2 * 128 + 128]
49	        for r in range(b + 1):
50	            last = k.pe.matmul(out, t.vd[:, r, h * 64:(h + 1) * 64], t.pz[:, tile(b, g, r) % 4, i * 128:(i + 1) * 128], start=False, stop=h >= 6 and r == b)
51	    last.then_inc(s.mx_pe, 1)
~~~

The same message puts values 2 at schedule.py line 101 and mix 1 at line 105. In zamba_back of the changed schedule, which calls on bank 4 stand around these two, and can a wait of mix for vd_dve 3 be met by what stands ahead of it on DVE?

~~~text
$ cat -n src/schedule.py | sed -n '84,146p'
84	    link.products(k)
85	def zamba_back(k):
86	    turn = lambda *which: [keys.turn(k, i) for i in which]
87	    project.gate_silu(k, 0)
88	    for g in range(2):
89	        scan.fade(k, 0, g, 0)
90	    link.values(k, 0)
91	    scan.fade(k, 1, 0, 0)
92	    for g in range(2):
93	        scan.mix(k, 0, g)
94	    gate.emit(k, 0)
95	    link.values(k, 1)
96	    scan.fade(k, 1, 0, 1)
97	    zoproj.project(k, 0, FRONT)
98	    gate.sums(k, 0)
99	    zoproj.project(k, 0, REAR)
100	    project.gate_silu(k, 1)
101	    link.values(k, 2)
102	    for r in range(2):
103	        scan.fade(k, 1, 1, r)
104	    for g in range(2):
105	        scan.mix(k, 1, g)
106	    gate.emit(k, 1)
107	    turn(0, 1, 2, 3)
108	    for b in range(3):
109	        outputs.arrived(k, 0, b)
110	    zoproj.project(k, 1, FRONT)
111	    gate.sums(k, 1)
112	    zoproj.add(k, 0)
113	    tokens.emit(k)
114	    zoproj.project(k, 1, REAR)
115	    project.gate_silu(k, 2)
116	    for r in range(3):
117	        scan.fade(k, 2, 0, r)
118	        turn(4 + 2 * r, 5 + 2 * r)
119	    zoproj.store(k, 0)
120	    turn(10, 11, 12, 13, 14, 15)
121	    fqkv.squares(k)
122	    fqkv.project(k)
123	    scan.mix(k, 2, 0)
124	    scan.fade(k, 2, 1, 0)
125	    fqkv.rotate(k)
126	    scan.fade(k, 2, 1, 1)
127	    attend.scores(k)
128	    attend.weigh(k)
129	    scan.fade(k, 2, 1, 2)
130	    attend.turn(k)
131	    scan.mix(k, 2, 1)
132	    attend.mix(k)
133	    gate.emit(k, 2)
134	    zoproj.project(k, 2, FRONT)
135	    gate.sums(k, 2)
136	    zoproj.project(k, 2, REAR)
137	    foproj.project(k)
138	    outputs.arrived(k, 1, 0)
139	    zoproj.add(k, 1)
140	    zoproj.store(k, 1)
141	    zoproj.add(k, 2)
142	    zoproj.store(k, 2)
143	    outputs.arrived(k, 1, 1)
144	    final.emit(k)
145	def run(tc, ins, outs):
146	    k = Kernel(tc, ins, outs)
~~~

The reads answered: scan.py line 41 awaits vd_dve b + 1, which is 2 for block 1, and schedule.py emits values 2 at line 101, ahead of mix 1 at line 105, so DVE can reach count 3. Does the check pass once block 1 awaits 3, with blocks 0 and 2 unchanged?

The message names PsumBankConflict in PSUM bank 4 on core 0: PE matmul from scan.py line 44 (skip product of mix 1) and the DVE product from link.py line 21 (values 2). Line 13 of link.py puts values 2 in bank 4. The changed zamba_back emits values 2 at schedule.py line 101 and mix 1 at line 105. The change set it off at scan.py line 41: vd_dve 3 became b + 1, which is 2 for block 1 and covers values 0 and 1 but not values 2. Fades q = 4 and 5 between them await fd_act 3 and 4, exponents emitted earlier. PE therefore writes bank 4 for mix 1 with nothing after the DVE read of values 2, which raises vd_dve to 3.

~~~diff
--- a/src/zamba/scan.py
+++ b/src/zamba/scan.py
@@ -38,7 +38,7 @@
     if g == 0:
         k.pe.wait_ge(s.zc_dve, 30)
         k.pe.wait_ge(s.cv_dve, 6)
-        k.pe.wait_ge(s.vd_dve, b + 1)
+        k.pe.wait_ge(s.vd_dve, (1, 3, 3)[b])
         k.pe.wait_ge(s.gt_dve, 2 * b)
         for j in range(4):
             k.pe.matmul(k.bank[4][:, j * 128:(j + 1) * 128], t.dskip[:, j, :], t.uT[:, j, b * 128:(b + 1) * 128], start=j == 0, stop=False)
~~~

The bank 4 conflict should go away, since PE enters mix 1 after the DVE read of values 2. No new cycle should arise, because values 2 stands ahead of mix 1 on both engines. The check likely passes; a conflict in bank 5 is the remaining doubt.

~~~text
tile_stack_glmedge_zamba_falcon3.py: 46 modules, 1636 lines
Relative error of output 0 in the simulator: 4.443e-03
Relative error of output 1 in the simulator: 6.694e-03
Relative error of output 2 in the simulator: 7.747e-03
1 passed
~~~

## Why

In link.py, values 2 transposes into PSUM bank 4, and DVE reads that bank before raising vd_dve to 3. In scan.py, mix writes bank 4 too. The change lowered mix's wait from vd_dve 3 to b + 1. For block 1 that is 2, enough for the vd slices its products take (r = 0 and 1), but not for the bank. PE could write the skip products of mix 1 while DVE's read was unordered with them. The run raised PsumBankConflict, naming scan.py line 44 and link.py line 21. With the wait at (1, 3, 3)[b] as the sole edit, the check passed, which isolates that count. In these runs, vd_dve 3 ahead of mix 1 covered both its vd operands and the DVE read of bank 4, while vd_dve 2 covered the operands alone and failed.

Read before the verdict: src/zamba/link.py:1-24, src/zamba/scan.py:1-50, src/common/arena.py:1-40, src/schedule.py:22-82, src/glmedge/down.py:1-54, docs/trainium-docs/memories/02-psum.md:180-216.
